# Will this change to a Trainium2 kernel pass its check?

The kernel runs 3 model parts in a row (bitnet, griffin, tinyllama) on the 8 cores of one Trainium2 chip. It is written with Tile and Bass and kept as a source tree under src/, which a build step joins into one file. The check builds it, runs it in the instruction-level simulator with the race detector on, and compares the outputs with a reference. The source before the change passes.

## The change

~~~diff
--- a/src/common/consts.py
+++ b/src/common/consts.py
@@ -12,6 +12,7 @@
     "eps": ("fix", 2304, [128, 1], F32),
     "one": ("fix", 2336, [128, 1], F32),
     "lnhalf": ("fix", 2368, [128, 1], F32),
+    "zero": ("fix", 6080, [128, 16]),
 }
 EPS = 1e-6
 def make(f):
@@ -30,9 +31,10 @@
             for k in (3, 5, 7):
                 nc.gpsimd.wait_ge(f.pool.sem, n)
                 n = f.pool.up(nc.gpsimd.affine_select(out=c.parity[:, odd, :], in_=c.parity[:, odd, :], pattern=[[0, 128]], compare_op=OP.not_equal, fill=0.0, base=-(k - odd), channel_multiplier=1))
+        f.dve.up(nc.vector.memset(c.zero[:], 0.0))
         f.dve.up(nc.vector.memset(c.eps[:], EPS))
         f.dve.up(nc.vector.memset(c.one[:], 1.0))
         n = f.dve.up(nc.vector.memset(c.lnhalf[:], -0.6931471805599453))
-        s.finish(f.dve, n, c.eps, c.one, c.lnhalf)
+        s.finish(f.dve, n, c.eps, c.one, c.lnhalf, c.zero)
         s.finish(f.pool, f.pool.at, c.ident, c.ones, c.causal, c.ones32, c.parity)
 
--- a/src/common/frame.py
+++ b/src/common/frame.py
@@ -15,5 +15,5 @@
         self.gathers = 0
     def place(self, prefix, table):
         return self.arena.place_all(prefix, table)
-ORDERED = {mybir.EngineType.PE, mybir.EngineType.Activation, mybir.EngineType.DVE, mybir.EngineType.SP}
+ORDERED = {mybir.EngineType.PE, mybir.EngineType.Activation, mybir.EngineType.DVE, mybir.EngineType.Pool}
 
--- /dev/null
+++ b/src/common/warm.py
@@ -0,0 +1,10 @@
+from src.common.lines import section
+def spin(f, s, count, bank):
+    zero, out = f.consts.zero, f.banks[bank]
+    for _ in range(count):
+        inst = f.nc.tensor.matmul(out[:], lhsT=f.consts.ident[:], rhs=zero[:, :1].broadcast_to([128, 512]), start=True, stop=True)
+    s.finish(f.pe, f.pe.up(inst), zero, f.consts.ident, out)
+def wait(f, name, count, bank=7):
+    with section(f, f"warm_{name}") as s:
+        spin(f, s, count, bank)
+
--- a/src/schedule.py
+++ b/src/schedule.py
@@ -2,7 +2,7 @@
 from src.bitnet import loads as bitnet_loads
 from src.bitnet.config import SPEC as BITNET_SPEC
 from src.bitnet.plan import BACK, FRONT, WEIGHTS
-from src.common import consts, vectors
+from src.common import consts, vectors, warm
 from src.common.exchange import gather
 from src.common.frame import ORDERED
 from src.griffin import branches, gates, prepare
@@ -42,6 +42,7 @@
     f.stream.load("bitnet_heads", bitnet_loads.heads(f, w))
     consts.make(f)
     f.ids.read_all()
+    warm.wait(f, "start", 16)
     vectors.turn(f, True)
     lift.run(f, m, w)
     mixed = [t[:] for t in (m.mixG0, m.mixG1, m.mixG2, m.mixG3)]
@@ -63,6 +64,7 @@
         for landing, z in ((b.zG0, b.z0), (b.zG1, b.z1), (b.zG2, b.z2)):
             wire.send(landing[:], z[:], EACH)
         wire.send(b.stats[:], b.row[:1, :], ROW)
+    warm.wait(f, "z", 6)
     low, high = b.remG[:64, 1:9, :], b.remG[64:, 0:8, :]
     with gather(f, [b.hidG0[:], b.hidG1[:], b.hidG2[:], low, high]) as wire:
         gate_up.run(f, b, w, hidden[2:], lower + griffin_loads.gate_r(f, gw))
@@ -71,6 +73,7 @@
         wire.send(low, b.rem[:64, :], EACH)
         wire.send(high, b.rem[:64, :], EACH)
     prepare.run(f, g)
+    warm.wait(f, "hid", 8)
     with gather(f, [g.xG0[:], g.xG1[:], g.stats[:]]) as wire:
         down.run(f, b, w, g, griffin_loads.branches(f, gw) + griffin_loads.gate_i(f, gw))
         wire.send(g.xG0[:], g.z0[:], EACH)
@@ -79,35 +82,40 @@
 def griffin(f, b, g, w, e, t, tw):
     hidden = griffin_loads.hidden(f, w)
     k, v = tiny_loads.past(f, e)
+    warm.wait(f, "x0", 14, bank=6)
     with gather(f, [g.uG0[:], g.uG1[:]]) as wire:
         branches.run(f, g, w, griffin_loads.out(f, w) + hidden[:1])
         wire.send(g.uG0[:], g.u0[:], EACH)
         wire.send(g.uG1[:], g.u1[:], EACH)
-    tiny_prepare.mask(f, e)
     back = f.place("bitnet_back", hand_back.PLAN)
-    own, shared = hand_back.landings(f)
-    with gather(f, [own[:], shared[:]]) as wire:
-        hand_back.turn(f, b, back)
-        wire.send(own[:], back.own[:], WHOLE)
-        wire.send(shared[:], back.shared[:], WHOLE)
+    hand_back.turn(f, b, back)
+    warm.wait(f, "u", 14)
     with gather(f, [g.mG0[:], g.mG1[:]]) as wire:
         gates.run(f, g, w, hidden[1:2] + [k])
         wire.send(g.mG0[:], g.m0[:], EACH)
         wire.send(g.mG1[:], g.m1[:], EACH)
-    hand_back.store(f, own, shared)
+    tiny_prepare.mask(f, e)
+    warm.wait(f, "m", 36)
     with gather(f, [g.zG0[:], g.zG1[:], g.stats[:]]) as wire:
         griffin_mix_out.run(f, g, w, (b.y0, b.y1), hidden[2:])
         wire.send(g.zG0[:], g.zb0[:], EACH)
         wire.send(g.zG1[:], g.zb1[:], EACH)
         wire.send(g.stats[:], g.row[:1, :], ROW)
     tiny_prepare.turn_keys(f, e, (0, 1, 2), (0, 1, 2))
+    own, shared = hand_back.landings(f)
+    with gather(f, [own[:], shared[:]]) as wire:
+        wire.send(own[:], back.own[:], WHOLE)
+        wire.send(shared[:], back.shared[:], WHOLE)
+    warm.wait(f, "z1", 18)
     landings = [x[:] for x in (g.hidG0, g.hidG1, g.hidG2, g.hidG3)]
     with gather(f, landings) as wire:
         griffin_gate_up.run(f, g, w, griffin_loads.down(f, w) + tiny_loads.keys_values(f, tw) + tiny_loads.queries(f, tw))
         for landing, hid in zip(landings, (g.hid0, g.hid1, g.hid2, g.hid3)):
             wire.send(landing, hid[:], EACH)
+    hand_back.store(f, own, shared)
     tiny_prepare.turn_keys(f, e, (3, 4, 5, 6), (1, 2, 3, 5))
     tiny_prepare.rotation(f, t)
+    warm.wait(f, "hid2", 18)
     with gather(f, [t.xG[:], e.stats[:]]) as wire:
         griffin_down.run(f, g, w, e, [v] + tiny_loads.out(f, tw))
         wire.send(t.xG[:], e.z[:], "R p j t -> S p R j t")
@@ -119,6 +127,7 @@
         griffin_back.turn(f, g, back)
         wire.send(own[:], back.own[:], WHOLE)
     tiny_prepare.turn_keys(f, e, (7, 8, 9, 10, 11), (5, 6, 7, 5, 6))
+    warm.wait(f, "x3", 8)
     griffin_back.store(f, own)
 def tinyllama(f, e, t, w):
     t = t.__class__({**vars(t), **vars(e)})
~~~

## Review

The change adds a zero tile at offset 6080, swaps SP for Pool in ORDERED, adds warm matmuls on banks 6 and 7, and moves the hand_back gather and store. Where in src/schedule.py is ORDERED used, and from which modules do hand_back and the griffin plan come?

~~~text
$ cat -n src/schedule.py | sed -n '1,80p'
1	from src.bitnet import attend, down, gate_up, hand_back, lift, mix_out
2	from src.bitnet import loads as bitnet_loads
3	from src.bitnet.config import SPEC as BITNET_SPEC
4	from src.bitnet.plan import BACK, FRONT, WEIGHTS
5	from src.common import consts, vectors
6	from src.common.exchange import gather
7	from src.common.frame import ORDERED
8	from src.griffin import branches, gates, prepare
9	from src.griffin import down as griffin_down
10	from src.griffin import gate_up as griffin_gate_up
11	from src.griffin import hand_back as griffin_back
12	from src.griffin import loads as griffin_loads
13	from src.griffin import mix_out as griffin_mix_out
14	from src.griffin.config import SPEC as GRIFFIN_SPEC
15	from src.griffin.plan import PLAN as GRIFFIN
16	from src.griffin.plan import WEIGHTS as GRIFFIN_WEIGHTS
17	from src.tinyllama import attend as tiny_attend
18	from src.tinyllama import loads as tiny_loads
19	from src.tinyllama import mix_out as tiny_mix_out
20	from src.tinyllama import prepare as tiny_prepare
21	from src.tinyllama import qkv, residual
22	from src.tinyllama.config import SPEC as TINYLLAMA_SPEC
23	from src.tinyllama.config import TOKENS as LAST
24	from src.tinyllama.plan import EARLY, LATE
25	from src.tinyllama.plan import WEIGHTS as TINYLLAMA_WEIGHTS
26	SPECS = {**BITNET_SPEC, **GRIFFIN_SPEC, **TINYLLAMA_SPEC}
27	EACH = "R p c -> S p R c"
28	ROW = "R p c -> S (R p) c"
29	WHOLE = "R p t c -> S R p t c"
30	def run(f):
31	    m, b, w = f.place("front", FRONT), f.place("back", BACK), f.place("bitnet_w", WEIGHTS)
32	    g, gw = f.place("griffin", GRIFFIN), f.place("griffin_w", GRIFFIN_WEIGHTS)
33	    e, t, tw = f.place("early", EARLY), f.place("late", LATE), f.place("tinyllama_w", TINYLLAMA_WEIGHTS)
34	    f.vectors = f.place("vector", vectors.PLAN)
35	    with f.tc.manual_schedule(engines=ORDERED):
36	        bitnet(f, m, b, w, g, gw)
37	        griffin(f, b, g, gw, e, t, tw)
38	        tinyllama(f, e, t, tw)
39	def bitnet(f, m, b, w, g, gw):
40	    out, hidden, lower = bitnet_loads.out_weights(f, w), bitnet_loads.gate_weights(f, w), bitnet_loads.down_weights(f, w)
41	    f.stream.load("bitnet_tokens", bitnet_loads.tokens(f, m) + [vectors.first_load(f)] + bitnet_loads.tables(f, m), engine=f.nc.scalar)
42	    f.stream.load("bitnet_heads", bitnet_loads.heads(f, w))
43	    consts.make(f)
44	    f.ids.read_all()
45	    vectors.turn(f, True)
46	    lift.run(f, m, w)
47	    mixed = [t[:] for t in (m.mixG0, m.mixG1, m.mixG2, m.mixG3)]
48	    with gather(f, mixed) as wire:
49	        attend.first(f, m, w, bitnet_loads.own_columns(f, m) + out)
50	        rides = ([vectors.rest_load(f)], hidden[:2], [], [])
51	        for i in (1, 2, 3, 4):
52	            if i == 4:
53	                mix_out.early(f, m, w, 0)
54	                mix_out.early(f, m, w, 1)
55	            attend.step(f, m, w, i, rides[i - 1])
56	            wire.send(mixed[i - 1], (m.mix0, m.mix1, m.mix2, m.mix3)[i - 1][:], EACH)
57	    lift.turn_own(f, m)
58	    vectors.turn(f, False)
59	    down.clear_repeats(f, w)
60	    with gather(f, [b.zG0[:], b.zG1[:], b.zG2[:], b.stats[:]]) as wire:
61	        mix_out.early(f, m, w, 2)
62	        mix_out.last(f, m, b, w)
63	        for landing, z in ((b.zG0, b.z0), (b.zG1, b.z1), (b.zG2, b.z2)):
64	            wire.send(landing[:], z[:], EACH)
65	        wire.send(b.stats[:], b.row[:1, :], ROW)
66	    low, high = b.remG[:64, 1:9, :], b.remG[64:, 0:8, :]
67	    with gather(f, [b.hidG0[:], b.hidG1[:], b.hidG2[:], low, high]) as wire:
68	        gate_up.run(f, b, w, hidden[2:], lower + griffin_loads.gate_r(f, gw))
69	        for landing, hid in ((b.hidG0, b.hid0), (b.hidG1, b.hid1), (b.hidG2, b.hid2)):
70	            wire.send(landing[:], hid[:], EACH)
71	        wire.send(low, b.rem[:64, :], EACH)
72	        wire.send(high, b.rem[:64, :], EACH)
73	    prepare.run(f, g)
74	    with gather(f, [g.xG0[:], g.xG1[:], g.stats[:]]) as wire:
75	        down.run(f, b, w, g, griffin_loads.branches(f, gw) + griffin_loads.gate_i(f, gw))
76	        wire.send(g.xG0[:], g.z0[:], EACH)
77	        wire.send(g.xG1[:], g.z1[:], EACH)
78	        wire.send(g.stats[:], g.row[:1, :], ROW)
79	def griffin(f, b, g, w, e, t, tw):
80	    hidden = griffin_loads.hidden(f, w)
~~~

ORDERED is read at src/schedule.py line 35 as the engines of manual_schedule, and the new src/common/warm.py imports section from src.common.lines and calls s.finish. How do section, finish and up order tiles and semaphores there?

~~~text
$ cat -n src/common/lines.py | sed -n '1,24p'
1	from contextlib import contextmanager
2	class Line:
3	    def __init__(self, tc, name):
4	        self.sem, self.at = tc.alloc_semaphore(name), 0
5	    def up(self, inst, by=1):
6	        inst.then_inc(self.sem, by)
7	        self.at += by
8	        return self.at
9	class Section:
10	    def __init__(self):
11	        self.done = {}
12	    def finish(self, line, value, *tensors):
13	        self.done.setdefault((line.sem, value), []).extend(t[:] for t in tensors)
14	@contextmanager
15	def section(f, name):
16	    lines = f.engines + f.stream.ring
17	    for line in lines:
18	        line.at = 0
19	    s = Section()
20	    with f.tc.tile_critical(name=name, done=s.done):
21	        yield s
22	        for line in lines:
23	            if line.at:
24	                s.done.setdefault((line.sem, line.at), [])
~~~

A section resets line.at to 0 and passes done pairs to tile_critical. What do the consts tiles hold, at which offsets, and how do the existing memsets signal their finish?

~~~text
$ cat -n src/common/consts.py | sed -n '1,37p'
1	from concourse import mybir
2	from src.common.arena import F32
3	from src.common.lines import section
4	OP = mybir.AluOpType
5	FAR = -(2.0**100)
6	PLAN = {
7	    "ident": ("fix", 0, [128, 128]),
8	    "ones": ("fix", 256, [128, 128]),
9	    "causal": ("fix", 512, [128, 128]),
10	    "ones32": ("fix", 768, [8, 128], F32),
11	    "parity": ("fix", 1280, [8, 2, 128], F32),
12	    "eps": ("fix", 2304, [128, 1], F32),
13	    "one": ("fix", 2336, [128, 1], F32),
14	    "lnhalf": ("fix", 2368, [128, 1], F32),
15	}
16	EPS = 1e-6
17	def make(f):
18	    nc = f.nc
19	    c = f.consts = f.place("const", PLAN)
20	    with section(f, "consts") as s:
21	        f.pool.up(nc.gpsimd.memset(c.ones[:], 1.0))
22	        f.pool.up(nc.gpsimd.memset(c.causal[:], 0.0))
23	        f.pool.up(nc.gpsimd.memset(c.ones32[:], 1.0))
24	        n = f.pool.up(nc.gpsimd.memset(c.parity[:], 1.0))
25	        nc.gpsimd.wait_ge(f.pool.sem, n)
26	        f.pool.up(nc.gpsimd.affine_select(out=c.ident[:], in_=c.ones[:], pattern=[[-1, 128]], compare_op=OP.is_equal, fill=0.0, base=0, channel_multiplier=1))
27	        f.pool.up(nc.gpsimd.affine_select(out=c.causal[:], in_=c.causal[:], pattern=[[-1, 128]], compare_op=OP.is_ge, fill=FAR, base=0, channel_multiplier=1))
28	        for odd in (0, 1):
29	            n = f.pool.up(nc.gpsimd.affine_select(out=c.parity[:, odd, :], in_=c.parity[:, odd, :], pattern=[[0, 128]], compare_op=OP.not_equal, fill=0.0, base=-(1 - odd), channel_multiplier=1))
30	            for k in (3, 5, 7):
31	                nc.gpsimd.wait_ge(f.pool.sem, n)
32	                n = f.pool.up(nc.gpsimd.affine_select(out=c.parity[:, odd, :], in_=c.parity[:, odd, :], pattern=[[0, 128]], compare_op=OP.not_equal, fill=0.0, base=-(k - odd), channel_multiplier=1))
33	        f.dve.up(nc.vector.memset(c.eps[:], EPS))
34	        f.dve.up(nc.vector.memset(c.one[:], 1.0))
35	        n = f.dve.up(nc.vector.memset(c.lnhalf[:], -0.6931471805599453))
36	        s.finish(f.dve, n, c.eps, c.one, c.lnhalf)
37	        s.finish(f.pool, f.pool.at, c.ident, c.ones, c.causal, c.ones32, c.parity)
~~~

The consts entry for the new tile uses the kind fix and offset 6080. How does the arena turn such an entry into an address, which regions does it hold, and where do the banks come from?

~~~text
$ cat -n src/common/arena.py | sed -n '1,41p'
1	from concourse import mybir
2	BF16, F32 = mybir.dt.bfloat16, mybir.dt.float32
3	BYTES = {BF16: 2, F32: 4}
4	SIZES = {
5	    "fix": 6144,
6	    "stem": 28160,
7	    "front": 32768,
8	    "work": 14336,
9	    "wide": 21120,
10	    "side": 16384,
11	    "pair": 16384,
12	    "deep": 34816,
13	    "tail": 21504,
14	    "last": 21184,
15	}
16	def _starts():
17	    out, at = {}, 0
18	    for zone, size in SIZES.items():
19	        out[zone] = at
20	        at += size
21	    return out, at
22	STARTS, TOTAL = _starts()
23	class Arena:
24	    def __init__(self, nc, stack):
25	        self.nc = nc
26	        self.base = (nc.sbuf_base + 31) // 32 * 32
27	        stack.enter_context(nc.sbuf_tensor("arena", [128, TOTAL + 32], mybir.dt.uint8))
28	        self.banks = [nc.alloc_psum_tensor(f"bank{i}", [128, 512], F32) for i in range(8)]
29	    def place(self, name, zone, at, shape, dtype=BF16):
30	        size = BYTES[dtype]
31	        for n in shape[1:]:
32	            size *= n
33	        assert at % 32 == 0 and at + size <= SIZES[zone], f"{name}: {at} + {size} is past the end of {zone}"
34	        return self.nc.alloc_sbuf_tensor_at(name, list(shape), dtype, offset=self.base + STARTS[zone] + at)
35	    def place_all(self, prefix, table):
36	        return Places({name: self.place(f"{prefix}_{name}", *row) for name, row in table.items()})
37	class Places:
38	    def __init__(self, tensors):
39	        self.__dict__.update(tensors)
40	def narrow(bank, cols):
41	    return bank[:, : cols // 2].bitcast(BF16)
~~~

The arena gives fix 6144 bytes per partition; zero takes 16 columns of 2 bytes, 6080 to 6112, so its end fits. Which other tables place tiles in fix or near 6080, and in which lines?

~~~text
$ grep -rnE '"fix"' src
src/griffin/plan.py:3:    "diag": ("fix", 3200, [128, 2, 4, 128]),
src/griffin/plan.py:5:    "soft": ("fix", 5248, [128, 2], F32),
src/griffin/plan.py:6:    "half_r": ("fix", 5280, [128, 2], F32),
src/griffin/plan.py:7:    "half_i": ("fix", 5312, [128, 2], F32),
src/griffin/plan.py:8:    "bsum": ("fix", 5344, [128, 2], F32),
src/griffin/plan.py:10:    "tmp": ("fix", 5376, [128, 2], F32),
src/common/arena.py:5:    "fix": 6144,
src/common/consts.py:7:    "ident": ("fix", 0, [128, 128]),
src/common/consts.py:8:    "ones": ("fix", 256, [128, 128]),
src/common/consts.py:9:    "causal": ("fix", 512, [128, 128]),
src/common/consts.py:10:    "ones32": ("fix", 768, [8, 128], F32),
src/common/consts.py:11:    "parity": ("fix", 1280, [8, 2, 128], F32),
src/common/consts.py:12:    "eps": ("fix", 2304, [128, 1], F32),
src/common/consts.py:13:    "one": ("fix", 2336, [128, 1], F32),
src/common/consts.py:14:    "lnhalf": ("fix", 2368, [128, 1], F32),
src/common/vectors.py:5:    "rows": ("fix", 2432, [128, 128]),
src/common/vectors.py:6:    "cols": ("fix", 2688, [128, 40], F32),
src/common/vectors.py:7:    "first_rows": ("fix", 2848, [32, 128]),
src/common/vectors.py:8:    "first_cols": ("fix", 3104, [128, 24], F32),
src/tinyllama/plan.py:3:    "stats": ("fix", 5408, [8, 48], F32),
src/tinyllama/plan.py:4:    "row": ("fix", 5600, [8, 48], F32),
src/tinyllama/plan.py:5:    "z": ("fix", 5792, [128, 2, 48]),
src/tinyllama/plan.py:6:    "mask": ("fix", 5984, [128, 2, 24]),
~~~

The fix rows show tinyllama mask at 5984 with the default 2-byte type: 2 times 24 times 2 is 96, ending at 6080 where zero starts. Which pages in docs/ describe done and manual_schedule?

~~~text
$ grep -rnE 'manual_schedule|done=|tile_critical' docs
(library or docs, not printed)
~~~

The grep pointed to docs/trainium-docs/programming-models/02-tile.md lines 118 to 194: which rules of done and of manual_schedule decide these sections?

~~~text
$ cat -n docs/trainium-docs/programming-models/02-tile.md | sed -n '133,206p'
(library or docs, not printed)
~~~

Those lines say that under done= Tile counts tensors that alloc_sbuf_tensor_at placed on shared bytes under different names as aliases, though not a tensor whose SBTensorHandle the kernel builds itself. In ordinary code and at the borders of a section it orders accesses to aliases as it orders overlapping accesses to one tensor. Which zone and offsets do back.own, back.shared and the landings take in src/bitnet/hand_back.py?

~~~text
$ cat -n src/bitnet/hand_back.py | sed -n '1,19p'
1	from src.common.lines import section
2	from src.common.tokens import turn_back
3	PLAN = {"own": ("work", 0, [64, 5, 256]), "shared": ("work", 2560, [32, 5, 128])}
4	def landings(f):
5	    nc = f.nc
6	    return (nc.dram_tensor("bitnet_own", [8, 64, 5, 256], f.outs[0].dtype, addr_space="Shared"), nc.dram_tensor("bitnet_shared", [8, 32, 5, 128], f.outs[0].dtype, addr_space="Shared"))
7	def turn(f, b, t):
8	    with section(f, "bitnet_back") as s:
9	        turn_back(f, s, b.y0[:], 64, f.banks[4], t.own[:, :, 0:128])
10	        turn_back(f, s, b.y1[:], 64, f.banks[5], t.own[:, :, 128:256])
11	        turn_back(f, s, b.y2[:], 32, f.banks[6], t.shared[:])
12	        s.finish(f.pe, f.pe.at, b.y0, b.y1, b.y2)
13	        s.finish(f.act, f.act.at, t.own, t.shared)
14	def store(f, own, shared):
15	    out = f.outs[0]
16	    for r in range(8):
17	        f.nc.sync.dma_start(out=out[:, 256 * r : 256 * (r + 1)].rearrange("(n p) c -> p n c", p=64), in_=own[r])
18	        rows, at = slice(160 * (r % 2), 160 * (r % 2 + 1)), 2048 + 128 * (r // 2)
19	        f.nc.sync.dma_start(out=out[rows, at : at + 128].rearrange("(n p) c -> p n c", p=32), in_=shared[r])
~~~

Between hand_back.turn and the moved gather stand gates, mask, mix_out and turn_keys; which zones and offsets do the griffin tiles written there take?

~~~text
$ cat -n src/griffin/plan.py | sed -n '1,53p'
1	from src.common.arena import F32
2	PLAN = {
3	    "diag": ("fix", 3200, [128, 2, 4, 128]),
4	    "stats": ("last", 20160, [8, 256], F32),
5	    "soft": ("fix", 5248, [128, 2], F32),
6	    "half_r": ("fix", 5280, [128, 2], F32),
7	    "half_i": ("fix", 5312, [128, 2], F32),
8	    "bsum": ("fix", 5344, [128, 2], F32),
9	    "row": ("last", 18240, [8, 256], F32),
10	    "tmp": ("fix", 5376, [128, 2], F32),
11	    "z0": ("work", 4864, [128, 256]),
12	    "z1": ("work", 5376, [128, 256]),
13	    "sq": ("work", 3840, [128, 2, 256]),
14	    "rbc": ("work", 5888, [128, 256], F32),
15	    "p": ("work", 6912, [128, 2, 260]),
16	    "u0": ("work", 7968, [128, 256]),
17	    "u1": ("work", 8480, [128, 256]),
18	    "side": ("work", 8992, [128, 2, 256]),
19	    "m0": ("work", 0, [128, 256]),
20	    "m1": ("work", 512, [128, 256]),
21	    "zb0": ("work", 1024, [128, 256]),
22	    "zb1": ("work", 1536, [128, 256]),
23	    "x1": ("work", 11840, [128, 2, 256], F32),
24	    "branch": ("tail", 15360, [128, 2, 256], F32),
25	    "keep": ("tail", 15360, [128, 2, 256], F32),
26	    "rest": ("tail", 17408, [128, 2, 256], F32),
27	    "open": ("tail", 19456, [128, 2, 256], F32),
28	    "feed": ("wide", 16384, [128, 2, 256], F32),
29	    "trail": ("wide", 18432, [128, 2, 256], F32),
30	    "yy0": ("work", 4864, [128, 256]),
31	    "yy1": ("work", 5376, [128, 256]),
32	}
33	for _j in (0, 1):
34	    PLAN[f"xG{_j}"] = ("pair", 4096 * _j, [128, 8, 256])
35	    PLAN[f"uG{_j}"] = ("pair", 8192 + 4096 * _j, [128, 8, 256])
36	    PLAN[f"mG{_j}"] = ("pair", 4096 * _j, [128, 8, 256])
37	    PLAN[f"zG{_j}"] = ("pair", 8192 + 4096 * _j, [128, 8, 256])
38	    for _i, _n in enumerate(("t", "gel", "v")):
39	        PLAN[f"{_n}{_j}"] = ("tail", 15360 + 1024 * (3 * _j + _i), [128, 256], F32)
40	for _j in range(4):
41	    PLAN[f"hid{_j}"] = ("work", (2048, 2560, 3072, 0)[_j], [128, 256])
42	    PLAN[f"hidG{_j}"] = ("wide", 4096 * _j, [128, 8, 256])
43	WEIGHTS = {
44	    "wu": ("last", 0, 2, 256),
45	    "wy": ("last", 8192, 2, 256),
46	    "wr": ("stem", 19968, 2, 256),
47	    "wi": ("stem", 0, 2, 256),
48	    "wo": ("stem", 8192, 2, 256),
49	    "wmg": ("front", 0, 2, 512),
50	    "wmu": ("front", 16384, 2, 512),
51	    "wmd": ("side", 0, 4, 256),
52	}
53	WEIGHTS = {f"{n}{j}": (zone, at + 16 * cols * j, [128, 8, cols]) for n, (zone, at, count, cols) in WEIGHTS.items() for j in range(count)}
~~~

The plans place back.own at work 0 with 5 times 256 times 2 = 2560 bytes, and m0, m1, zb0, zb1 at work 0, 512, 1024, 1536. Does src/griffin/gates.py write m0 and m1 ahead of the moved send?

~~~text
$ cat -n src/griffin/gates.py | sed -n '1,48p'
1	from concourse import mybir
2	from src.common.lines import section
3	from src.griffin.feed import feed
4	ACT, OP = mybir.ActivationFunctionType, mybir.AluOpType
5	FLOOR = 2.0**-60
6	def run(f, g, w, rides):
7	    nc = f.nc
8	    with section(f, "griffin_gates") as s:
9	        outs = [bank[:, :256] for bank in f.banks[:4]]
10	        for j, out in enumerate(outs):
11	            inst = feed(f, out, (w.wr0, w.wi0)[j // 2], j % 2, g.uG0, True, False)
12	            if j == 0:
13	                f.stream.issue(s, rides, after=(f.pe, f.pe.up(inst)))
14	        ready = [f.pe.up(feed(f, out, (w.wr1, w.wi1)[j // 2], j % 2, g.uG1, False, True)) for j, out in enumerate(outs)]
15	        s.finish(f.pe, f.pe.at, w.wr0, w.wi0, w.wr1, w.wi1, g.uG0, g.uG1)
16	        for j in range(4):
17	            out, half = ((g.keep, g.half_r), (g.open, g.half_i))[j // 2]
18	            nc.scalar.wait_ge(f.pe.sem, ready[j])
19	            f.act.up(nc.scalar.activation(out=out[:, j % 2, :], in_=f.banks[j][:, :256], func=ACT.Tanh, bias=half[:, j % 2 : j % 2 + 1], scale=0.5))
20	        s.finish(f.act, f.act.at, g.half_r, g.half_i, *f.banks[:4])
21	        opened = f.act.at
22	        for i in (0, 1):
23	            one(f, g, s, i, opened)
24	def one(f, g, s, i, opened):
25	    nc = f.nc
26	    keep, rest, open_, feed_, trail = (t[:, i, :] for t in (g.keep, g.rest, g.open, g.feed, g.trail))
27	    u, m = (g.u0, g.u1)[i], (g.m0, g.m1)[i]
28	    soft = g.soft[:, i : i + 1]
29	    nc.scalar.wait_ge(f.act.sem, opened)
30	    kept = f.act.up(nc.scalar.activation(out=keep, in_=keep, func=ACT.Exp, scale=soft, bias=soft))
31	    nc.vector.wait_ge(f.act.sem, kept)
32	    at = f.dve.up(nc.vector.scalar_tensor_tensor(out=rest, in0=keep, scalar=-1.0, in1=keep, op0=OP.mult, op1=OP.mult))
33	    nc.vector.wait_ge(f.dve.sem, at)
34	    at = f.dve.up(nc.vector.tensor_scalar(out=rest, in0=rest, scalar1=1.0, scalar2=FLOOR, op0=OP.add, op1=OP.max))
35	    nc.scalar.wait_ge(f.dve.sem, at)
36	    n = f.act.up(nc.scalar.activation(out=rest, in_=rest, func=ACT.Ln))
37	    nc.scalar.wait_ge(f.act.sem, n)
38	    n = f.act.up(nc.scalar.activation(out=rest, in_=rest, func=ACT.Exp, scale=0.5, bias=f.consts.lnhalf[:]))
39	    at = f.dve.up(nc.vector.scalar_tensor_tensor(out=feed_, in0=open_, scalar=1.0, in1=u[:], op0=OP.add, op1=OP.mult))
40	    nc.vector.wait_ge(f.act.sem, n)
41	    nc.vector.wait_ge(f.dve.sem, at)
42	    at = f.dve.up(nc.vector.tensor_tensor(out=feed_, in0=feed_, in1=rest, op=OP.mult))
43	    nc.vector.wait_ge(f.dve.sem, at)
44	    at = f.dve.up(nc.vector.tensor_tensor_scan(out=trail, data0=keep, data1=feed_, initial=0.0, op0=OP.mult, op1=OP.add))
45	    nc.vector.wait_ge(f.dve.sem, at)
46	    at = f.dve.up(nc.vector.tensor_tensor(out=m[:], in0=trail, in1=g.side[:, i, :], op=OP.mult))
47	    s.finish(f.act, n, g.soft, f.consts.lnhalf)
48	    s.finish(f.dve, at, u, m, g.keep, g.rest, g.open, g.feed, g.trail, g.side)
~~~

gates.py line 46 writes m0 and m1 on DVE inside the griffin_gates section, ahead of the moved send. Does the library track which placed tensor owns bytes, so that a read through back.own after a write through m0 is reported or refused?

~~~text
$ grep -rnE 'uninitiali[sz]ed read|unwritten|another tensor|stale read|last written by|other tensor'"'"'s|overwritten by' lib/concourse
(library or docs, not printed)
~~~

The grep pointed to lib/concourse/bass_interp_rust.pyi lines 462 and 1170; what read does the simulator raise on at 455 to 470?

~~~text
$ cat -n lib/concourse/bass_interp_rust.pyi | sed -n '452,474p'
(library or docs, not printed)
~~~

By default (check_uninitialized_reads of ShadowMemory is True; it is turned off for a run that does not test the values of its data), a read there raises on bytes that no write has reached or that a different tensor wrote last. Does the check on the changed kernel raise on a read of back.own's bytes after m0's write?

## Verdict

1. The change keeps hand_back.turn ahead of gates but moves the sends of back.own and back.shared behind griffin mix_out and turn_keys.
2. back.own lies at work 0 with 5*256*2 = 2560 bytes on 64 partitions (hand_back.py line 3). m0 and m1 lie at work 0 and 512 (griffin/plan.py lines 19-20), 512 bytes each, 128 partitions.
3. Before, the send of back.own stood ahead of gates.
4. Now DVE writes m0 and m1 (gates.py line 46) between fill and send. alloc_sbuf_tensor_at places the two on shared bytes under different names, and under done= Tile orders accesses to such aliases at the borders of a section, so this is likely no race: the send reads overwritten bytes. While check_uninitialized_reads of ShadowMemory keeps its default True, a read of bytes that a different tensor wrote last raises (bass_interp_rust.pyi lines 461-463).
5. back.shared at 2560-3840 meets hid1 and hid2 (griffin/plan.py line 41) after the send.
6. zero at fix 6080-6112 starts where mask ends, 5984+96, and the zone ends at 6144: closed. Its memset is counted in the DVE value of consts.make.
7. Warm matmuls list zero, ident and the bank in done; the sections order the banks.
8. The swap of SP for Pool is open: written order likely can run, but collective internals were not read.
9. Step 4 weighs most.

Forecast: bad read.

## The check

~~~text
tile_stack_bitnet_griffin_tinyllama.py: 43 modules, 1590 lines
E   concourse.bass_interp.WorkerFailure: Worker process crashed during simulation: 1 (exit code 1), 2 (exit code 1), 3 (exit code 1), 4 (exit code 1), 5 (exit code 1), 6 (exit code 1), 7 (exit code 1)
E   Worker 1 raised RuntimeError: Attempt to read data for sbuf tensor timed_kernel/bitnet_back_own_1665 (id: 212) accessed memory that's potentially conflicting with
E     - timed_kernel/griffin_m0_200 (debug: Some(OpDebugInfo(OpDebugInfoData { op_name: None, tensorizer_id: None, filename: Some("tile_stack_bitnet_griffin_tinyllama.py"), lineno: Some(37), bass_funcname: Some("common_arena__Arena.place"), kernel_name: Some("test_tile_stack_bitnet_griffin_tinyllama:timed_kernel"), 
E     - timed_kernel/griffin_m1_201 (debug: Some(OpDebugInfo(OpDebugInfoData { op_name: None, tensorizer_id: None, filename: Some("tile_stack_bitnet_griffin_tinyllama.py"), lineno: Some(37), bass_funcname: Some("common_arena__Arena.place"), kernel_name: Some("test_tile_stack_bitnet_griffin_tinyllama:timed_kernel"), 
E     - timed_kernel/griffin_zb0_202 (debug: Some(OpDebugInfo(OpDebugInfoData { op_name: None, tensorizer_id: None, filename: Some("tile_stack_bitnet_griffin_tinyllama.py"), lineno: Some(37), bass_funcname: Some("common_arena__Arena.place"), kernel_name: Some("test_tile_stack_bitnet_griffin_tinyllama:timed_kernel"), 
E     - timed_kernel/griffin_zb1_203 (debug: Some(OpDebugInfo(OpDebugInfoData { op_name: None, tensorizer_id: None, filename: Some("tile_stack_bitnet_griffin_tinyllama.py"), lineno: Some(37), bass_funcname: Some("common_arena__Arena.place"), kernel_name: Some("test_tile_stack_bitnet_griffin_tinyllama:timed_kernel"), 
E    [len(self.mem_ids) = 214]
E   caused by RuntimeError: in instruction I-2013: OpDebugInfo(OpDebugInfoData { op_name: None, tensorizer_id: None, filename: Some("tile_stack_bitnet_griffin_tinyllama.py"), lineno: Some(223), bass_funcname: Some("common_exchange__Wire.send"), kernel_name: Some("test_tile_stack_bitnet_griffin_tinyllama:timed_kernel"), 
E   (The other workers' errors are in this exception's `raised`, and on stderr.)
1 failed
~~~

## Finding the cause

The output answers yes: the read of bitnet_back_own in Wire.send meets griffin_m0, m1, zb0 and zb1. Which zones and offsets do the bitnet tiles of src/bitnet/plan.py take, so that a place free from hand_back.turn to the moved send can be found?

~~~text
$ cat -n src/bitnet/plan.py | sed -n '1,70p'
1	from src.common.arena import F32
2	FRONT = {
3	    "x0": ("stem", 0, [128, 2560]),
4	    "x1": ("stem", 5120, [128, 2560]),
5	    "x2": ("stem", 10240, [128, 2560]),
6	    "hT": ("stem", 15360, [128, 20, 320]),
7	    "junk": ("work", 0, [128, 2560]),
8	    "cs": ("work", 5120, [128, 2, 3, 64]),
9	    "css": ("work", 6656, [128, 2, 3, 128]),
10	    "turns": ("work", 8192, [128, 2, 320]),
11	    "ss": ("work", 9472, [128, 4], F32),
12	    "rs": ("work", 9504, [128, 4], F32),
13	    "xo": ("work", 9536, [128, 3, 256]),
14	    "xs": ("work", 11072, [128, 2, 128]),
15	    "xT": ("work", 12736, [128, 800]),
16	    "k": ("pair", 5120, [128, 320]),
17	    "vT": ("pair", 5760, [128, 320]),
18	    "v": ("pair", 6400, [128, 3, 128]),
19	}
20	for _b in (0, 1):
21	    for _i, _n in enumerate(("swap", "t1", "t2", "q")):
22	        FRONT[f"{_n}{_b}"] = ("pair", 2560 * _b + 640 * _i, [128, 320])
23	    FRONT[f"p{_b}"] = ("pair", 7168 + 1408 * _b, [128, 704])
24	    FRONT[f"pT{_b}"] = ("pair", 9984 + 1152 * _b, [128, 576])
25	    FRONT[f"peak{_b}"] = ("pair", 14848 + 96 * _b, [128, 4], F32)
26	    FRONT[f"sum{_b}"] = ("pair", 14880 + 96 * _b, [128, 4], F32)
27	    FRONT[f"inv{_b}"] = ("pair", 14912 + 96 * _b, [128, 4], F32)
28	for _h in range(4):
29	    FRONT[f"mix{_h}"] = ("pair", 12288 + 640 * _h, [128, 320])
30	    FRONT[f"mixG{_h}"] = ("wide", 5120 * _h, [128, 8, 320])
31	BACK = {
32	    "x1": ("work", 0, [128, 800], F32),
33	    "z0": ("work", 3200, [128, 320]),
34	    "z1": ("work", 3840, [128, 320]),
35	    "z2": ("work", 4480, [128, 160]),
36	    "sq": ("work", 4800, [128, 800]),
37	    "rbc": ("work", 6400, [128, 320], F32),
38	    "rem": ("work", 9600, [128, 320]),
39	    "y0": ("work", 10240, [128, 320]),
40	    "y1": ("work", 10880, [128, 320]),
41	    "y2": ("work", 11520, [128, 160]),
42	    "stats": ("last", 16384, [8, 480], F32),
43	    "row": ("last", 18304, [8, 480], F32),
44	    "zG0": ("stem", 0, [128, 8, 320]),
45	    "zG1": ("stem", 5120, [128, 8, 320]),
46	    "zG2": ("stem", 10240, [128, 8, 160]),
47	    "remG": ("wide", 15360, [128, 9, 320]),
48	}
49	for _j in range(3):
50	    BACK[f"hid{_j}"] = ("work", 7680 + 640 * _j, [128, 320])
51	    BACK[f"hidG{_j}"] = ("wide", 5120 * _j, [128, 8, 320])
52	for _b in (0, 1):
53	    for _i, _n in enumerate(("g", "g2", "u")):
54	        BACK[f"{_n}{_b}"] = ("pair", 1280 * (3 * _b + _i), [128, 320], F32)
55	WEIGHTS = {
56	    "wkv0": ("front", 0, [128, 10, 256]),
57	    "wkv1": ("front", 5120, [128, 10, 256]),
58	    "wg0": ("deep", 0, [128, 8, 496]),
59	    "wu0": ("deep", 7936, [128, 8, 368]),
60	    "wg1": ("deep", 13824, [128, 8, 496]),
61	    "wu1": ("deep", 21760, [128, 8, 368]),
62	    "wg2": ("deep", 27648, [128, 4, 496]),
63	    "wu2": ("deep", 31616, [128, 4, 368]),
64	    "wd3": ("tail", 18432, [128, 4, 384]),
65	}
66	for _i in range(4):
67	    WEIGHTS[f"wq{_i}"] = ("front", 10240 + 5120 * _i, [128, 10, 256])
68	    WEIGHTS[f"wo{_i}"] = ("side", 3840 * _i, [128, 5, 384])
69	for _j in range(3):
70	    WEIGHTS[f"wd{_j}"] = ("tail", 6144 * _j, [128, 8, 384])
~~~

Which rows in src/ place tiles in deep, side, last, work or wide?

~~~text
$ grep -rnE '"(deep|side|last|work|wide)", |"work",' src
src/griffin/plan.py:4:    "stats": ("last", 20160, [8, 256], F32),
src/griffin/plan.py:9:    "row": ("last", 18240, [8, 256], F32),
src/griffin/plan.py:11:    "z0": ("work", 4864, [128, 256]),
src/griffin/plan.py:12:    "z1": ("work", 5376, [128, 256]),
src/griffin/plan.py:13:    "sq": ("work", 3840, [128, 2, 256]),
src/griffin/plan.py:14:    "rbc": ("work", 5888, [128, 256], F32),
src/griffin/plan.py:15:    "p": ("work", 6912, [128, 2, 260]),
src/griffin/plan.py:16:    "u0": ("work", 7968, [128, 256]),
src/griffin/plan.py:17:    "u1": ("work", 8480, [128, 256]),
src/griffin/plan.py:18:    "side": ("work", 8992, [128, 2, 256]),
src/griffin/plan.py:19:    "m0": ("work", 0, [128, 256]),
src/griffin/plan.py:20:    "m1": ("work", 512, [128, 256]),
src/griffin/plan.py:21:    "zb0": ("work", 1024, [128, 256]),
src/griffin/plan.py:22:    "zb1": ("work", 1536, [128, 256]),
src/griffin/plan.py:23:    "x1": ("work", 11840, [128, 2, 256], F32),
src/griffin/plan.py:28:    "feed": ("wide", 16384, [128, 2, 256], F32),
src/griffin/plan.py:29:    "trail": ("wide", 18432, [128, 2, 256], F32),
src/griffin/plan.py:30:    "yy0": ("work", 4864, [128, 256]),
src/griffin/plan.py:31:    "yy1": ("work", 5376, [128, 256]),
src/griffin/plan.py:41:    PLAN[f"hid{_j}"] = ("work", (2048, 2560, 3072, 0)[_j], [128, 256])
src/griffin/plan.py:42:    PLAN[f"hidG{_j}"] = ("wide", 4096 * _j, [128, 8, 256])
src/griffin/plan.py:44:    "wu": ("last", 0, 2, 256),
src/griffin/plan.py:45:    "wy": ("last", 8192, 2, 256),
src/griffin/plan.py:51:    "wmd": ("side", 0, 4, 256),
src/griffin/hand_back.py:3:PLAN = {"own": ("work", 6912, [128, 2, 256])}
src/tinyllama/plan.py:7:    "sq": ("last", 19264, [128, 2, 48]),
src/tinyllama/plan.py:8:    "k": ("deep", 0, [128, 24, 320]),
src/tinyllama/plan.py:9:    "v": ("deep", 15360, [128, 24, 320]),
src/tinyllama/plan.py:36:    "wq0": ("last", 0, [128, 8, 512]),
src/tinyllama/plan.py:37:    "wq1": ("last", 8192, [128, 8, 512]),
src/tinyllama/plan.py:38:    "wkv": ("deep", 30720, [128, 16, 128]),
src/bitnet/plan.py:7:    "junk": ("work", 0, [128, 2560]),
src/bitnet/plan.py:8:    "cs": ("work", 5120, [128, 2, 3, 64]),
src/bitnet/plan.py:9:    "css": ("work", 6656, [128, 2, 3, 128]),
src/bitnet/plan.py:10:    "turns": ("work", 8192, [128, 2, 320]),
src/bitnet/plan.py:11:    "ss": ("work", 9472, [128, 4], F32),
src/bitnet/plan.py:12:    "rs": ("work", 9504, [128, 4], F32),
src/bitnet/plan.py:13:    "xo": ("work", 9536, [128, 3, 256]),
src/bitnet/plan.py:14:    "xs": ("work", 11072, [128, 2, 128]),
src/bitnet/plan.py:15:    "xT": ("work", 12736, [128, 800]),
(64 lines in all)
~~~

In which loads do the tinyllama tiles k and v, keys_values and queries reach their places, as src/tinyllama/loads.py has it?

~~~text
$ cat -n src/tinyllama/loads.py | sed -n '1,10p'
1	def past(f, t):
2	    return [(out, [(out[:], f.ins[name][:, 0].rearrange("b (p j) e -> p b (j e)", j=5))]) for out, name in ((t.k, "tinyllama_k_past"), (t.v, "tinyllama_v_past"))]
3	def keys_values(f, w):
4	    k, v = (f.ins[n][:, :].rearrange("(k p) c -> p k c", p=128) for n in ("tinyllama_w_k", "tinyllama_w_v"))
5	    return [(w.wkv, [(w.wkv[:, :, :64], k), (w.wkv[:, :, 64:], v)])]
6	def queries(f, w):
7	    halves = f.ins["tinyllama_w_q"][:, :].rearrange("(h k p) c -> h p k c", h=2, p=128)
8	    return [(t, [(t[:], halves[i])]) for i, t in enumerate((w.wq0, w.wq1))]
9	def out(f, w):
10	    return [(w.wo, [(w.wo[:], f.ins["tinyllama_w_o"][:, :].rearrange("(k p) c -> p k c", p=128))])]
~~~

Between the turn and the moved send stands turn_keys; which tiles does src/tinyllama/prepare.py read and write in it?

~~~text
$ cat -n src/tinyllama/prepare.py | sed -n '1,50p'
1	from concourse import mybir
2	from src.common.arena import narrow
3	from src.common.consts import FAR
4	from src.common.lines import section
5	from src.common.vectors import col
6	OP = mybir.AluOpType
7	def mask(f, t):
8	    nc = f.nc
9	    with section(f, "tinyllama_mask") as s:
10	        n = f.pool.up(nc.gpsimd.memset(t.mask[:], 0.0))
11	        for i in (0, 1):
12	            view, base = t.mask[:, i, :], 128 * i
13	            nc.gpsimd.wait_ge(f.pool.sem, n)
14	            n = f.pool.up(nc.gpsimd.affine_select(out=view, in_=view, pattern=[[-8, 24]], compare_op=OP.is_ge, fill=FAR, base=base, channel_multiplier=1))
15	            nc.gpsimd.wait_ge(f.pool.sem, n)
16	            n = f.pool.up(nc.gpsimd.affine_select(out=view, in_=view, pattern=[[8, 24]], compare_op=OP.is_ge, fill=FAR, base=7 - base, channel_multiplier=-1))
17	        s.finish(f.pool, n, t.mask)
18	def rotation(f, t):
19	    nc = f.nc
20	    cos, sin = col(f, "tinyllama_cos"), col(f, "tinyllama_sin")
21	    rot, eye = (x[:].rearrange("p (b h e) -> p b h e", b=2, h=2) for x in (t.rot, f.consts.ident))
22	    with section(f, "tinyllama_rotation") as s:
23	        f.pool.up(nc.gpsimd.memset(t.q[:], 0.0))
24	        f.pool.up(nc.gpsimd.memset(t.total[:], 1.0))
25	        f.dve.up(nc.vector.tensor_scalar(out=rot[:, :, 1, :], in0=eye[:, :, 0, :], scalar1=sin, scalar2=None, op0=OP.mult))
26	        n = f.dve.up(nc.vector.tensor_scalar(out=rot[:, :, 0, :], in0=eye[:, :, 1, :], scalar1=sin, scalar2=-1.0, op0=OP.mult, op1=OP.mult))
27	        nc.vector.wait_ge(f.dve.sem, n)
28	        n = f.dve.up(nc.vector.scalar_tensor_tensor(out=t.rot[:], in0=f.consts.ident[:], scalar=cos, in1=t.rot[:], op0=OP.mult, op1=OP.add))
29	        s.finish(f.dve, n, t.rot, f.consts.ident, f.vectors.cols)
30	        s.finish(f.pool, f.pool.at, t.q, t.total)
31	def turn_keys(f, t, pairs, banks):
32	    nc, freed = f.nc, {}
33	    with section(f, f"tinyllama_keys{pairs[0]}") as s:
34	        for i, (pair, bank) in enumerate(zip(pairs, banks)):
35	            if bank in freed:
36	                nc.tensor.wait_ge(*freed[bank])
37	            view = narrow(f.banks[bank], 640)
38	            for j in range(5):
39	                for b in (0, 1):
40	                    inst = nc.tensor.transpose(view[64 * b : 64 * b + 64, 128 * j : 128 * (j + 1)], t.k[:, 2 * pair + b, 64 * j : 64 * (j + 1)], f.consts.ident[:])
41	            n = f.pe.up(inst)
42	            if i % 2:
43	                nc.vector.wait_ge(f.pe.sem, n)
44	                line, at = f.dve, f.dve.up(nc.vector.tensor_copy(out=t.kT[:, pair, :], in_=view))
45	            else:
46	                nc.scalar.wait_ge(f.pe.sem, n)
47	                line, at = f.act, f.act.up(nc.scalar.copy(out=t.kT[:, pair, :], in_=view))
48	            freed[bank] = (line.sem, at)
49	            s.finish(line, at, t.kT, f.banks[bank])
50	        s.finish(f.pe, n, t.k, f.consts.ident)
~~~

The rows show deep holding bitnet gate_up weights, k at 0 to 15360, v at 15360 to 30720 and wkv from 30720; v rides in griffin_down, after the moved send. Does check.log name a conflicting read besides back.own's, or warnings on the warm sections?

~~~text
$ grep -rnE 'raised|[Ww]arn|conflicting with|uninitialized|Race|DrainError|drain' check.log
33:RuntimeError: Attempt to read data for sbuf tensor timed_kernel/bitnet_back_own_1665 (id: 212) accessed memory that's potentially conflicting with
56:RuntimeError: Attempt to read data for sbuf tensor timed_kernel/bitnet_back_own_1665 (id: 212) accessed memory that's potentially conflicting with
79:RuntimeError: Attempt to read data for sbuf tensor timed_kernel/bitnet_back_own_1665 (id: 212) accessed memory that's potentially conflicting with
102:RuntimeError: Attempt to read data for sbuf tensor timed_kernel/bitnet_back_own_1665 (id: 212) accessed memory that's potentially conflicting with
125:RuntimeError: Attempt to read data for sbuf tensor timed_kernel/bitnet_back_own_1665 (id: 212) accessed memory that's potentially conflicting with
148:RuntimeError: Attempt to read data for sbuf tensor timed_kernel/bitnet_back_own_1665 (id: 212) accessed memory that's potentially conflicting with
171:RuntimeError: Attempt to read data for sbuf tensor timed_kernel/bitnet_back_own_1665 (id: 212) accessed memory that's potentially conflicting with
191:E   Worker 1 raised RuntimeError: Attempt to read data for sbuf tensor timed_kernel/bitnet_back_own_1665 (id: 212) accessed memory that's potentially conflicting with
198:E   (The other workers' errors are in this exception's `raised`, and on stderr.)
~~~

For the place in deep: which lines of src/ read or write the bitnet gate_up weights wg and wu, or load v, so that the free span is confirmed?

~~~text
$ grep -rnE 'wg[0-2]|wu[0-2]|\bt\.v\b|\[v\]|"w[gu]|lower|hidden\[' src
src/griffin/plan.py:44:    "wu": ("last", 0, 2, 256),
src/griffin/branches.py:14:            inst = feed(f, out, (w.wu0, w.wy0)[j // 2], j % 2, g.xG0, True, False)
src/griffin/branches.py:21:        ready = [f.pe.up(feed(f, outs[i], w.wu1, i, g.xG1, False, True)) for i in (0, 1)]
src/griffin/branches.py:26:        s.finish(f.pe, f.pe.at, w.wu0, w.wy0, w.wu1, w.wy1, g.xG0, g.xG1)
src/griffin/loads.py:6:    u, y = pieces(f, (w.wu0, w.wu1), "griffin_w_u"), pieces(f, (w.wy0, w.wy1), "griffin_w_y")
src/schedule.py:40:    out, hidden, lower = bitnet_loads.out_weights(f, w), bitnet_loads.gate_weights(f, w), bitnet_loads.down_weights(f, w)
src/schedule.py:51:        rides = ([vectors.rest_load(f)], hidden[:2], [], [])
src/schedule.py:70:        gate_up.run(f, b, w, hidden[2:], lower + griffin_loads.gate_r(f, gw))
src/schedule.py:87:        branches.run(f, g, w, griffin_loads.out(f, w) + hidden[:1])
src/schedule.py:94:        gates.run(f, g, w, hidden[1:2] + [k])
src/schedule.py:100:        griffin_mix_out.run(f, g, w, (b.y0, b.y1), hidden[2:])
src/schedule.py:120:        griffin_down.run(f, g, w, e, [v] + tiny_loads.out(f, tw))
src/tinyllama/loads.py:2:    return [(out, [(out[:], f.ins[name][:, 0].rearrange("b (p j) e -> p b (j e)", j=5))]) for out, name in ((t.k, "tinyllama_k_past"), (t.v, "tinyllama_v_past"))]
src/tinyllama/attend.py:57:                lhsT, rhs = (t.v[:, 2 * pair + b, 64 * j : 64 * (j + 1)], t.pT[:, j, cols]) if j < 5 else (t.v2[:], t.pTn[:, cols])
src/tinyllama/attend.py:60:    s.finish(f.pe, n, t.v, t.v2, t.pT, t.pTn)
src/bitnet/plan.py:58:    "wg0": ("deep", 0, [128, 8, 496]),
src/bitnet/plan.py:59:    "wu0": ("deep", 7936, [128, 8, 368]),
src/bitnet/plan.py:60:    "wg1": ("deep", 13824, [128, 8, 496]),
src/bitnet/plan.py:61:    "wu1": ("deep", 21760, [128, 8, 368]),
src/bitnet/plan.py:62:    "wg2": ("deep", 27648, [128, 4, 496]),
src/bitnet/plan.py:63:    "wu2": ("deep", 31616, [128, 4, 368]),
src/bitnet/loads.py:42:    for j, (a, b) in enumerate(((w.wg0, w.wu0), (w.wg1, w.wu1), (w.wg2, w.wu2))):
src/bitnet/gate_up.py:11:    t, z = (((w.wg0, w.wu0), b.zG0), ((w.wg1, w.wu1), b.zG1), ((w.wg2, w.wu2), b.zG2))[piece]
src/bitnet/gate_up.py:40:        s.finish(f.pe, ready, w.wg0, w.wu0, w.wg1, w.wu1, w.wg2, w.wu2, b.zG0, b.zG1, b.zG2)
~~~

The lists answer the question: check.log names back.own in each conflicting read, and bitnet's wg and wu are last named in bitnet gate_up.py line 40, which lists them as finished, ahead of griffin; v loads in griffin_down. Deep 15360 to 19200 is thus free from turn to send. Does moving own and shared there make the check pass?

The message names a read of bitnet_back_own in Wire.send whose bytes meet griffin_m0, m1, zb0 and zb1. back.own lies at work 0 to 2560 (src/bitnet/hand_back.py line 3); m0 and m1 lie at 0 and 512, zb0 and zb1 at 1024 and 1536 (src/griffin/plan.py lines 19 to 22). In the changed src/schedule.py, hand_back.turn fills own ahead of gates, then gates.py line 46 writes m0 and m1 and griffin mix_out writes zb0 and zb1, and after that the moved wire.send(own[:], back.own[:], WHOLE) reads. The change moved this send behind both stages and left the place of own as it was. Before, the send stood ahead of gates and read own intact.

~~~diff
--- a/src/bitnet/hand_back.py
+++ b/src/bitnet/hand_back.py
@@ -1,6 +1,6 @@
 from src.common.lines import section
 from src.common.tokens import turn_back
-PLAN = {"own": ("work", 0, [64, 5, 256]), "shared": ("work", 2560, [32, 5, 128])}
+PLAN = {"own": ("deep", 15360, [64, 5, 256]), "shared": ("deep", 17920, [32, 5, 128])}
 def landings(f):
     nc = f.nc
     return (nc.dram_tensor("bitnet_own", [8, 64, 5, 256], f.outs[0].dtype, addr_space="Shared"), nc.dram_tensor("bitnet_shared", [8, 32, 5, 128], f.outs[0].dtype, addr_space="Shared"))
~~~

The kernel likely passes: own at deep 15360 to 17920 and shared at 17920 to 19200 meet bitnet gate_up weights, finished earlier, and tinyllama v, whose load is written after the send. The new Pool order and SP, now outside ORDERED, remain the open risk.

~~~text
tile_stack_bitnet_griffin_tinyllama.py: 43 modules, 1590 lines
Relative error of output 0 in the simulator: 6.138e-03
Relative error of output 1 in the simulator: 7.782e-03
Relative error of output 2 in the simulator: 7.734e-03
1 passed
~~~

## Why

In the changed src/schedule.py, hand_back.turn fills back.own ahead of gates, but its send stands behind griffin mix_out. back.own lay at work 0 to 2560; m0, m1, zb0 and zb1 take bytes of that range, and gates.py line 46 writes m0 and m1 between fill and send. The failing run names bitnet_back_own, read in Wire.send, as potentially conflicting with griffin_m0, m1, zb0 and zb1. With own and shared at deep 15360 and 17920, and the changed order kept, the check passed; that patch moved both tiles together, so the runs do not show whether shared had to move.

In these runs, back.own failed where other tensors on its bytes were written between its fill and its send, and held where no such write stood between them.

Read before the verdict: src/schedule.py:1-80, src/common/lines.py:1-24, src/common/consts.py:1-37, src/common/arena.py:1-41, docs/trainium-docs/programming-models/02-tile.md:133-206, src/bitnet/hand_back.py:1-19, src/griffin/plan.py:1-53, src/griffin/gates.py:1-48, lib/concourse/bass_interp_rust.pyi:452-474.
